# Will this change to a Trainium2 kernel pass its check?

The kernel runs 3 model parts in a row (ast, sdxl, stablelm) on the 8 cores of one Trainium2 chip. It is written with Tile and Bass and kept as a source tree under src/, which a build step joins into one file. The check builds it, runs it in the instruction-level simulator with the race detector on, and compares the outputs with a reference. The source before the change passes.

## The change

~~~diff
--- a/src/ast/attention.py
+++ b/src/ast/attention.py
@@ -18,7 +18,7 @@
     tally.wait(nc.vector, mark)
     bias, banks = p.wide_of("b_o", i), k.arena.banks[4:6]
     seeds = [seed(k, bank, n, (0, p.x[:, at : at + n], bias[:, at : at + n])) for (_, _, at, n), bank in zip(PIECES, banks)]
-    k.stream.window(10, k.exchange.left("mix_last"))
+    k.stream.window(19, k.exchange.left("mix_last"))
     filler()
     project(k, p, f"ast{i}_o", p.mix_in, PIECES, banks, seeds, HEADS.phases(p.got), meanwhile)
 
--- a/src/ast/config.py
+++ b/src/ast/config.py
@@ -4,6 +4,7 @@
 CHUNKS = 6
 OWN_BLOCKS = 12
 DOWN = 6
+UP = 3
 PIECES = (("", 0, 0, 384), ("", 384, 384, 384))
 NORM_BANKS = ((0, 2, False), (2, 3, True), (3, 5, False), (5, 6, True))
 EPS = 1e-5
--- a/src/ast/layer.py
+++ b/src/ast/layer.py
@@ -28,7 +28,7 @@
         else:
             qkv(k, p, i, x, lambda: (memory.turn(k, sdxl), k.warm(2, k.arena.banks[2])))
         v_bias = lambda u, i=i: p.cols.by_layer("b_v", i, u)[:HEAD]
-        attend(k, p, HEADS, window=31, v_bias=v_bias)
+        attend(k, p, HEADS, windows=(22, 0), v_bias=v_bias)
         if i == 0:
             more_loads()
             out(k, p, i, lambda: k.warm(4, k.arena.banks[3]), lambda: k.warm(2, k.arena.banks[3]))
--- a/src/ast/mlp.py
+++ b/src/ast/mlp.py
@@ -1,4 +1,4 @@
-from src.ast.config import CHUNKS, DOWN, EPS, NORM_BANKS, OWN_BLOCKS, PIECES
+from src.ast.config import CHUNKS, DOWN, EPS, NORM_BANKS, OWN_BLOCKS, PIECES, UP
 from src.common.dims import OWN, P
 from src.common.mlp import Mlp, Norm, hid_ready, hidden, seeds, share
 from src.common.residual import accumulate, settle
@@ -16,7 +16,8 @@
         bias=lambda name, m: cols.get(("b_up", i), m),
         wide=(f"b_down{i}", p.wide_of("b_down", i)),
         norm=norm,
-        entry=lambda name, m: (f"ast{i}_up", m, m == OWN_BLOCKS - 1),
+        entry=lambda name, m, j: (f"ast{i}_up{j // UP}", j % UP, m),
+        done=lambda name, m: [f"ast{i}_up{n}" for n in range(CHUNKS // UP) if m == OWN_BLOCKS - 1],
         windows=dict(pair=(21, 29)[i]),
     )
     share(k, p, norm, p.x, filler)
--- a/src/ast/plan.py
+++ b/src/ast/plan.py
@@ -1,4 +1,4 @@
-from src.ast.config import CHUNKS, DOWN, HEADS, LAYERS, OWN_BLOCKS, WIDTH
+from src.ast.config import CHUNKS, DOWN, HEADS, LAYERS, OWN_BLOCKS, UP, WIDTH
 from src.common.heads import HeadRows, V_COLS
 from src.common.arena import KEPT, KEPT_PLAN, SHARED, SHARED_PLAN
 from src.common.consts import Columns
@@ -50,8 +50,8 @@
         of = lambda key: k.ins[f"ast_w_{key}"][i]
         out.append(Entry(f"ast{i}_kq", CHUNKS, Grouped(of("k"), GROUP), Grouped(of("q"), GROUP)))
         out.append(Entry(f"ast{i}_v", CHUNKS, Grouped(of("v"), GROUP)))
-        out.append(Entry(f"ast{i}_up", CHUNKS, rows(of("up"), 0, CHUNKS)))
         out.append(Entry(f"ast{i}_o", CHUNKS, HeadRows(of("o"), HEADS)))
+        out += [Entry(f"ast{i}_up{n}", UP, rows(of("up"), UP * n, UP)) for n in range(CHUNKS // UP)]
         out += [Entry(f"ast{i}_down{n}", DOWN, rows(of("down"), DOWN * n, DOWN)) for n in range(OWN_BLOCKS // DOWN)]
     return out
 class Plan:
@@ -87,5 +87,5 @@
         first = [Side("x", lambda: k.side("x", self.x_in[:], k.ins["ast_x"][:, :]), 1536)]
         w = weights(k)
         wide = [Side(f"ast_wide{i}{key}", lambda i=i, key=key: self.load_wide(k, i, (key,)), 1536) for i in range(LAYERS) for key in WIDE_KEYS]
-        return first + w[0:4] + wide[0:2] + w[4:8] + memory + w[8:10] + wide[2:4] + w[10:]
+        return first + w[0:3] + wide[0:2] + w[3:9] + memory + w[9:10] + wide[2:4] + w[10:]
 
--- a/src/common/attend.py
+++ b/src/common/attend.py
@@ -1,17 +1,17 @@
 from src.common.dims import ACTF, ALU, AXIS, BF16, DIE, HEAD, P, SCALE, UNIT
 from src.common.heads import by_chunk, mix_plan
 from src.common.tally import Slot
-def attend(k, p, heads, window, before=None, gelu=True, v_bias=None):
+def attend(k, p, heads, windows, before=None, gelu=True, v_bias=None):
     ex, nc = k.exchange, k.nc
     att = Attention(k, heads, p)
-    k.stream.ahead = 4
-    k.stream.window(window, ex.left("v"))
-    k.stream.ahead = 3
+    k.stream.window(windows[0], ex.left("v"))
     def after_unit(u):
         ex.drain("k0", "k", "v")
         for tally in (k.act, k.dve):
             tally.wait(nc.gpsimd, tally.at)
         last = u == heads.units - 1
+        if u == 1:
+            k.stream.window(windows[1], ex.left(heads.arrival(0)))
         ex.send(heads.arrival(u), mix_plan(heads, u, p.mixT, p.mix_in), distances=range(DIE))
         if last:
             n = ex.sent("past").at // 8
--- a/src/common/mlp.py
+++ b/src/common/mlp.py
@@ -6,9 +6,9 @@
         self.eps, self.gain, self.shift, self.banks = eps, gain, shift, banks
         self.groups, self.lands_on, self.layer_norm = groups, lands_on, layer_norm
 class Mlp:
-    def __init__(self, layer, chunks, blocks, gated, bias, wide, norm, entry, windows):
+    def __init__(self, layer, chunks, blocks, gated, bias, wide, norm, entry, done, windows):
         self.layer, self.chunks, self.blocks, self.gated = layer, chunks, blocks, gated
-        self.bias, self.wide, self.groups, self.norm, self.entry, self.windows = bias, wide, norm.groups, norm, entry, windows
+        self.bias, self.wide, self.groups, self.norm, self.entry, self.done, self.windows = bias, wide, norm.groups, norm, entry, done, windows
         self.width = chunks * P
 def share(k, p, c, x, filler=None, buffer=None):
     nc, ex = k.nc, k.exchange
@@ -36,6 +36,9 @@
     tally, mark = p.x_mark
     tally.wait(k.nc.vector, mark)
     return [seed(k, bank, n, (0, p.x[:, at : at + n], c.wide[1][:, at : at + n])) for (_, _, at, n), bank in zip(pieces, banks)]
+def weights(k, c, name, m, j):
+    entry, chunk, block = c.entry(name, m, j)
+    return k.stream.use(entry)[:, chunk, block * P : (block + 1) * P]
 def hidden(k, p, c, between={}):
     nc, banks = k.nc, k.arena.banks
     unit, p.hid_marks = 0, {}
@@ -47,12 +50,10 @@
         tally.wait(nc.tensor, mark)
         for m, i in first:
             bank = banks[len(names) * m + i]
-            entry, block, _ = c.entry(names[i], m)
-            w = k.stream.use(entry)
             if n == 0:
                 bank.claim(nc.tensor)
             ins = nc.tensor.matmul(
-                bank.ap[:, :OWN], lhsT=w[:, j, block * P : (block + 1) * P], rhs=p.hT_all[:, 0, j, :], start=n == 0, stop=n == len(p.h_ready) - 1
+                bank.ap[:, :OWN], lhsT=weights(k, c, names[i], m, j), rhs=p.hT_all[:, 0, j, :], start=n == 0, stop=n == len(p.h_ready) - 1
             )
             if n == len(p.h_ready) - 1:
                 together[m, i] = k.pe.tick(ins)
@@ -72,8 +73,6 @@
             out = p.hid[:, m, cols]
             for i, name in enumerate(names):
                 bank = banks[(len(names) * unit + i) % 6]
-                entry, block, last = c.entry(name, m)
-                w = k.stream.use(entry)
                 if slots == (0,) and (m, i) in together:
                     mark = together[m, i]
                 else:
@@ -81,14 +80,15 @@
                     for j in range(c.chunks):
                         ins = nc.tensor.matmul(
                             bank.ap[:, : n * OWN].rearrange("p (r n) -> p r n", r=n),
-                            lhsT=w[:, j, block * P : (block + 1) * P],
+                            lhsT=weights(k, c, name, m, j),
                             rhs=p.hT_all[:, slots[0] : slots[-1] + 1, j, :],
                             start=j == 0,
                             stop=j == c.chunks - 1,
                         )
                     mark = k.pe.tick(ins)
-                if last and slots is c.groups[-1][0]:
-                    k.stream.release(entry, mark)
+                if slots is c.groups[-1][0]:
+                    for entry in c.done(name, m):
+                        k.stream.release(entry, mark)
                 bias, src = c.bias(name, m), bank.ap[:, : n * OWN]
                 if i == 0:
                     act = p.acts[unit % 2] if c.gated else None
--- a/src/sdxl/layer.py
+++ b/src/sdxl/layer.py
@@ -9,7 +9,7 @@
     p.x_mark = x_mark
     qkv(k, p, y0)
     gather()
-    attend(k, p, HEADS, window=39, before=lambda: memory.send(k, p), gelu=False)
+    attend(k, p, HEADS, windows=(13, 13), before=lambda: memory.send(k, p), gelu=False)
 def rest(k, p, y0, after_share, steps, meanwhile):
     p.load_wide(k, ("b_co", "b_down"))
     memory.clear_q2(k, p)
--- a/src/sdxl/mlp.py
+++ b/src/sdxl/mlp.py
@@ -24,7 +24,8 @@
         bias=lambda name, m: cols.get(f"b_{name}", m),
         wide=("sdxl_b_down", p.wide_of("b_down")),
         norm=norm,
-        entry=lambda name, m: (f"sdxl_{name}{m // 5}", m % 5, m % 5 == 4),
+        entry=lambda name, m, j: (f"sdxl_{name}{m // 5}", j, m % 5),
+        done=lambda name, m: [f"sdxl_{name}{m // 5}"] if m % 5 == 4 else [],
         windows={"die": 34, 25: 25},
     )
     tally, mark = p.got["past"]
--- a/src/sdxl/self_attention.py
+++ b/src/sdxl/self_attention.py
@@ -32,7 +32,7 @@
                 yield a - at, y0[:, a % WRAP : a % WRAP + z - a], bias[:, a:z]
     seeds = [seed(k, bank, cols, *sources(at, cols)) for (_, _, at, cols), bank in zip(PIECES, banks)]
     k.stream.ahead = 5
-    k.stream.window(52, k.exchange.left("mix_last"))
+    k.stream.window(65, k.exchange.left("mix_last"))
     ex.sent("y0").wait(nc.scalar, ex.sent("y0").at)
     project(k, p, "sdxl_o", p.mix_in, PIECES, banks, seeds, HEADS.phases(p.got))
 
~~~

## Review

The change splits the weight entry ast{i}_up into two entries of three chunks, reorders the load list and moves the stream windows. The first question is where the weight stream is defined: which lines hold window, use, release and ahead?

~~~text
$ grep -rnE 'stream\.|class .*Stream|def window|def use|def release|ahead' src
src/sdxl/self_attention.py:21:    k.stream.window(13, k.exchange.left("die_b"))
src/sdxl/self_attention.py:34:    k.stream.ahead = 5
src/sdxl/self_attention.py:35:    k.stream.window(52, k.exchange.left("mix_last"))
src/sdxl/mlp.py:32:    k.stream.ahead = 4
src/sdxl/mlp.py:37:    k.stream.ahead = 5
src/sdxl/mlp.py:38:    k.stream.window(17, (k.pe, k.pe.at))
src/sdxl/mlp.py:55:                w = k.stream.use(f"sdxl_down{m // 5}")
src/sdxl/mlp.py:74:        k.stream.release(f"sdxl_down{i}")
src/sdxl/memory.py:40:    w = k.stream.use("sdxl_ck")
src/sdxl/memory.py:49:    k.stream.release("sdxl_ck", m)
src/sdxl/memory.py:56:    w = k.stream.use("sdxl_cv")
src/sdxl/memory.py:61:    k.stream.release("sdxl_cv", m)
src/sdxl/cross_attention.py:13:        w = k.stream.use(f"sdxl_cq{half}")
src/sdxl/cross_attention.py:23:        k.stream.release(f"sdxl_cq{half}", m)
src/sdxl/cross_attention.py:121:    k.stream.window(52)
src/schedule.py:30:        k.stream.add(stream_order(k, a, s, q))
src/schedule.py:31:        k.stream.window(9)
src/schedule.py:62:    print("loads outside the windows:", k.stream.late)
src/common/stream.py:21:class Stream:
src/common/stream.py:28:        self.ahead = 3
src/common/stream.py:34:    def use(self, name, eng=None):
src/common/stream.py:42:    def use_chunk(self, name, c):
src/common/stream.py:47:    def release(self, name, mark=None):
src/common/stream.py:49:    def window(self, kilobytes, *after):
src/common/stream.py:84:        if len(self.steps) >= self.ahead:
src/common/stream.py:85:            tally, mark = self.steps[-self.ahead]
src/common/mlp.py:51:            w = k.stream.use(entry)
src/common/mlp.py:64:            k.stream.window(c.windows[got], k.exchange.left(got))
src/common/mlp.py:71:                k.stream.window(c.windows[unit])
src/common/mlp.py:76:                w = k.stream.use(entry)
src/common/mlp.py:91:                    k.stream.release(entry, mark)
src/common/attend.py:7:    k.stream.ahead = 4
src/common/attend.py:8:    k.stream.window(window, ex.left("v"))
src/common/attend.py:9:    k.stream.ahead = 3
src/common/qkv.py:42:            k.stream.release(f"{s.layer}_v")
src/common/qkv.py:48:    k.stream.release(f"{s.layer}_kq")
src/common/qkv.py:62:        w = k.stream.use_chunk(f"{s.layer}_kq", c)
src/common/qkv.py:69:        w = k.stream.use_chunk(f"{s.layer}_v", c)
src/common/qkv.py:73:    w = k.stream.use(f"{s.layer}_kq")
src/common/qkv.py:97:    w = k.stream.use(f"{s.layer}_v")
(50 lines in all)
~~~

The stream class starts at line 21 of src/common/stream.py, with window at line 49 and ahead used at line 84. The question for this file is how window, use and release place loads in SBUF and what orders them against readers.

~~~text
$ cat -n src/common/stream.py | sed -n '1,80p'
1	from src.common.arena import RING
2	from src.common.dims import P
3	from src.common.tally import Tally
4	STEP = 3200
5	AHEAD = 5
6	class Entry:
7	    def __init__(self, name, chunks, *sources):
8	        self.name, self.chunks, self.sources, cols = name, chunks, [], 0
9	        for src in sources:
10	            self.sources.append((cols, src.shape[-1], src))
11	            cols += src.shape[-1]
12	        self.cols = cols
13	        self.bytes = 2 * chunks * cols
14	        self.offset = self.ap = None
15	        self.steps = []
16	        self.marks = []
17	        self.freed = None
18	class Side:
19	    def __init__(self, name, emit, size):
20	        self.name, self.emit, self.bytes = name, emit, size
21	class Stream:
22	    def __init__(self, k):
23	        self.k, self.nc, self.eng = k, k.nc, k.nc.sync
24	        self.sems = [Tally(k.tc, f"load{i}") for i in range(2 * AHEAD)]
25	        self.queue, self.resident, self.by_name, self.late = [], [], {}, []
26	        self.head = 0
27	        self.steps = []
28	        self.ahead = 3
29	    def add(self, items):
30	        self.queue += items
31	        for e in items:
32	            assert e.name not in self.by_name, e.name
33	            self.by_name[e.name] = e
34	    def use(self, name, eng=None):
35	        e = self.by_name[name]
36	        while e.ap is None:
37	            self.late.append(self.queue[0].name)
38	            assert self._next(), f"{name}: the ring is too small for this order"
39	        for tally, mark in e.marks:
40	            tally.wait(eng or self.nc.tensor, mark)
41	        return e.ap
42	    def use_chunk(self, name, c):
43	        e = self.by_name[name]
44	        end, tally, mark = next(s for s in e.steps if s[0] > c)
45	        tally.wait(self.nc.tensor, mark)
46	        return e.ap[:, c, :]
47	    def release(self, name, mark=None):
48	        self.by_name[name].freed = self.k.pe.at if mark is None else mark
49	    def window(self, kilobytes, *after):
50	        left = 1024 * kilobytes
51	        while self.queue and self.queue[0].bytes <= left:
52	            size = self.queue[0].bytes
53	            for tally, mark in after:
54	                tally.wait(self.eng, mark)
55	            if not self._next():
56	                return
57	            left -= size
58	    def _next(self):
59	        e = self.queue[0]
60	        if isinstance(e, Side):
61	            self.queue.pop(0)
62	            e.emit()
63	            return True
64	        at = self.head if self.head + e.bytes <= RING else 0
65	        over = [r for r in self.resident if r.offset < at + e.bytes and r.offset + r.bytes > at]
66	        if any(r.freed is None for r in over):
67	            return False
68	        self.queue.pop(0)
69	        for r in over:
70	            self.k.pe.wait(self.eng, r.freed)
71	        self.resident = [r for r in self.resident if r not in over] + [e]
72	        e.offset = at
73	        flat = self.k.arena.ring[:, at // 2 : at // 2 + e.bytes // 2]
74	        e.ap = flat.rearrange("p (c m) -> p c m", c=e.chunks)
75	        step = min([max(1, STEP // (2 * e.cols)), *(src.group for _, _, src in e.sources if isinstance(src, Grouped))])
76	        for c in range(0, e.chunks, step):
77	            part = slice(c, min(c + step, e.chunks))
78	            self._step([(e.ap[p, c, at : at + n], ap) for at, n, src in e.sources for p, c, ap in parts(src, part)])
79	            e.steps.append((part.stop, *self.steps[-1]))
80	        e.marks = self.steps[-AHEAD:]
~~~

Lines 34 to 80 of src/common/stream.py showed that _next refuses a place over an unreleased resident, waits on each released one with the pe tally, and keeps the last AHEAD step marks, so release marks guard the ring. The diff changes release and use order in the shared MLP. This part asks how hidden in src/common/mlp.py uses entries between its windows, so that a release mark can be tied to the last reader.

~~~text
$ cat -n src/common/mlp.py | sed -n '1,80p'
1	from src.common.dims import ACTF, ALU, OWN, P
2	from src.common.norm import layer_norm
3	from src.common.residual import seed
4	class Norm:
5	    def __init__(self, eps, gain, shift, banks, groups, lands_on=(), **layer_norm):
6	        self.eps, self.gain, self.shift, self.banks = eps, gain, shift, banks
7	        self.groups, self.lands_on, self.layer_norm = groups, lands_on, layer_norm
8	class Mlp:
9	    def __init__(self, layer, chunks, blocks, gated, bias, wide, norm, entry, windows):
10	        self.layer, self.chunks, self.blocks, self.gated = layer, chunks, blocks, gated
11	        self.bias, self.wide, self.groups, self.norm, self.entry, self.windows = bias, wide, norm.groups, norm, entry, windows
12	        self.width = chunks * P
13	def share(k, p, c, x, filler=None, buffer=None):
14	    nc, ex = k.nc, k.exchange
15	    buffer = p.hT_all if buffer is None else buffer
16	    out = buffer[:, 0]
17	    for eng in (nc.vector, nc.scalar):
18	        for _, name in c.groups[1:]:
19	            ex.sent(name).wait(eng, ex.sent(name).at)
20	        if p.h_pair_read:
21	            p.h_pair_read[0].wait(eng, p.h_pair_read[1])
22	    p.h_ready = layer_norm(k, x, c.eps, c.banks, c.gain, c.shift, out=out, filler=filler, **c.layer_norm)
23	    for tally in (k.dve, k.act):
24	        tally.wait(nc.gpsimd, tally.at)
25	    if c.lands_on:
26	        ex.drain(*c.lands_on)
27	    src = out.rearrange("p c n -> p (c n)")
28	    to_slot = lambda me, to: [(src, buffer[:, me ^ to].rearrange("p c n -> p (c n)"))]
29	    for slots, name in c.groups[1:]:
30	        for slot in slots:
31	            ex.send(name, to_slot, distances=(slot,))
32	    for _, name in c.groups[1:]:
33	        p.got[name] = ex.got(name)
34	def seeds(k, p, c, pieces, banks):
35	    k.loaded(c.wide[0], k.nc.vector)
36	    tally, mark = p.x_mark
37	    tally.wait(k.nc.vector, mark)
38	    return [seed(k, bank, n, (0, p.x[:, at : at + n], c.wide[1][:, at : at + n])) for (_, _, at, n), bank in zip(pieces, banks)]
39	def hidden(k, p, c, between={}):
40	    nc, banks = k.nc, k.arena.banks
41	    unit, p.hid_marks = 0, {}
42	    names = ("gate", "up") if c.gated else ("up",)
43	    k.warm(1, banks[5])
44	    together = {}
45	    first = [(m, i) for m in range(6 // len(names)) for i in range(len(names))]
46	    for n, (j, tally, mark) in enumerate(p.h_ready):
47	        tally.wait(nc.tensor, mark)
48	        for m, i in first:
49	            bank = banks[len(names) * m + i]
50	            entry, block, _ = c.entry(names[i], m)
51	            w = k.stream.use(entry)
52	            if n == 0:
53	                bank.claim(nc.tensor)
54	            ins = nc.tensor.matmul(
55	                bank.ap[:, :OWN], lhsT=w[:, j, block * P : (block + 1) * P], rhs=p.hT_all[:, 0, j, :], start=n == 0, stop=n == len(p.h_ready) - 1
56	            )
57	            if n == len(p.h_ready) - 1:
58	                together[m, i] = k.pe.tick(ins)
59	    for slots, got in c.groups:
60	        if got:
61	            tally, mark = p.got[got]
62	            tally.wait(nc.tensor, mark)
63	        if c.windows.get(got):
64	            k.stream.window(c.windows[got], k.exchange.left(got))
65	        n = len(slots)
66	        cols = slice(slots[0] * OWN, (slots[-1] + 1) * OWN)
67	        for m in range(c.blocks):
68	            if unit in between:
69	                between[unit]()
70	            if unit in c.windows:
71	                k.stream.window(c.windows[unit])
72	            out = p.hid[:, m, cols]
73	            for i, name in enumerate(names):
74	                bank = banks[(len(names) * unit + i) % 6]
75	                entry, block, last = c.entry(name, m)
76	                w = k.stream.use(entry)
77	                if slots == (0,) and (m, i) in together:
78	                    mark = together[m, i]
79	                else:
80	                    bank.claim(nc.tensor)
~~~

Hazards to follow are a reader of an evicted ring entry, an unreleased blocker, a stale step mark and a left count met early. The shared attend gains a second window at u == 1. This part asks what is sent before it and which engines run beside it.

~~~text
$ cat -n src/common/attend.py | sed -n '1,75p'
1	from src.common.dims import ACTF, ALU, AXIS, BF16, DIE, HEAD, P, SCALE, UNIT
2	from src.common.heads import by_chunk, mix_plan
3	from src.common.tally import Slot
4	def attend(k, p, heads, window, before=None, gelu=True, v_bias=None):
5	    ex, nc = k.exchange, k.nc
6	    att = Attention(k, heads, p)
7	    k.stream.ahead = 4
8	    k.stream.window(window, ex.left("v"))
9	    k.stream.ahead = 3
10	    def after_unit(u):
11	        ex.drain("k0", "k", "v")
12	        for tally in (k.act, k.dve):
13	            tally.wait(nc.gpsimd, tally.at)
14	        last = u == heads.units - 1
15	        ex.send(heads.arrival(u), mix_plan(heads, u, p.mixT, p.mix_in), distances=range(DIE))
16	        if last:
17	            n = ex.sent("past").at // 8
18	            ex.send("past", lambda me, to: [(k.ident[:32, 0:1], k.token[:, n : n + 1])], distances=(DIE,))
19	            p.got["past"] = ex.got("past")
20	    ready = [(k.pool, p.ones), *p.k_marks]
21	    for eng in (nc.scalar, nc.vector):
22	        for name in heads.arrivals():
23	            ex.sent(name).wait(eng, ex.sent(name).at)
24	    if before:
25	        before()
26	    att.run(ready, p, after_unit, v_bias)
27	    for name in heads.arrivals():
28	        p.got[name] = ex.got(name)
29	    if gelu:
30	        nc.scalar.preload_act_table(ACTF.Gelu_apprx_tanh)
31	class Attention:
32	    def __init__(self, k, heads, p):
33	        self.k, self.h = k, heads
34	        self.Q, self.K, self.V, self.mixT, self.PT, self.mixn = p.Q, p.K, p.V, p.mixT, p.PT, p.mixn
35	        b = k.arena.banks
36	        self.s_banks, self.t_banks, self.a_bank, self.r_bank = b[0:4], b[4:6], b[6], b[7]
37	        self.turn_bank = Slot(self.r_bank.ap[:HEAD])
38	        self.turn_bank.credits = list(self.r_bank.credits)
39	        self.nm2, self.nmb, self.recs = p.maxima
40	        self.maxima, self.rows, self.row_read, self.t_marks, self.norm_marks = {}, {}, {}, {}, {}
41	        self.scored = self.exps = 0
42	    def run(self, ready, p, after_unit, v_bias):
43	        self.far_k, self.far_v, self.after_unit, self.v_bias = (p.got["k0"], p.got["k"]), p.got["v"], after_unit, v_bias
44	        self.q_marks, self.v_marks = p.q_marks, p.v_marks
45	        for tally, mark in ready:
46	            tally.wait(self.k.nc.tensor, mark)
47	        last = self.last = self.h.units - 1
48	        steps = [(u, tb, half) for u in range(1, last + 1) for tb in range(3) for half in range(2)]
49	        def scores(n=1):
50	            for step in steps[:n]:
51	                self.score(*step)
52	            del steps[:n]
53	        for half in range(2):
54	            for tb in range(3):
55	                self.half(tb, half)
56	                self.k.warm(1, self.a_bank, 4 * P if (half, tb) == (0, 2) else 2 * P)
57	        scores(2)
58	        self.row(0, 0)
59	        self.block(0, 0, 0)
60	        self.row(0, 1)
61	        self.block(0, 0, 1)
62	        scores(1)
63	        self.block(0, 1, 0)
64	        scores(1)
65	        self.row(0, 2)
66	        self.block(0, 1, 1)
67	        self.block_values(0, 0, self.a_bank)
68	        scores(1)
69	        self.block(0, 2, 0)
70	        scores(1)
71	        self.block(0, 2, 1)
72	        self.block_values(0, 1, self.a_bank)
73	        scores(2)
74	        self.row(1)
75	        scores(1)
~~~

The windows of attend wait on ex.left of a name. This part asks where left, sent, got and send are defined.

~~~text
$ grep -rnE 'def (left|sent|send|got|drain|arrival|side|loaded|phases|memory_items|wide_of|load_wide)|Side\(|KEPT_BYTES|AHEAD' src
src/sdxl/mlp.py:76:def send_slot(k, p, slot):
src/sdxl/plan.py:58:    def wide_of(self, key):
src/sdxl/plan.py:63:    def memory_items(self, k):
src/sdxl/plan.py:65:            Side("mem", lambda: k.side("mem", self.mem[:], k.ins["sdxl_mem"][:, :]), 4096),
src/sdxl/plan.py:68:    def load_wide(self, k, keys):
src/sdxl/memory.py:66:def send(k, p):
src/common/arena.py:32:KEPT_BYTES = 34176
src/common/arena.py:33:SHARED = KEPT + KEPT_BYTES
src/common/core.py:31:    def side(self, name, out, in_, queue=None):
src/common/core.py:35:    def loaded(self, name, *engines):
src/common/stream.py:5:AHEAD = 5
src/common/stream.py:24:        self.sems = [Tally(k.tc, f"load{i}") for i in range(2 * AHEAD)]
src/common/stream.py:80:        e.marks = self.steps[-AHEAD:]
src/common/exchange.py:15:    def sent(self, name):
src/common/exchange.py:19:    def left(self, name):
src/common/exchange.py:21:    def send(self, name, plan, distances=range(CORES), ends=None):
src/common/exchange.py:61:    def got(self, name):
src/common/exchange.py:63:    def drain(self, *names):
src/common/qkv.py:51:def send(k, p, name, plan, tallies=None):
src/common/heads.py:10:    def arrival(self, unit):
src/common/heads.py:12:    def arrivals(self):
src/common/heads.py:14:    def phases(self, got):
src/ast/plan.py:80:    def wide_of(self, key, layer, cols=WIDTH):
src/ast/plan.py:82:    def load_wide(self, k, i, keys=WIDE_KEYS):
src/ast/plan.py:87:        first = [Side("x", lambda: k.side("x", self.x_in[:], k.ins["ast_x"][:, :]), 1536)]
src/ast/plan.py:89:        wide = [Side(f"ast_wide{i}{key}", lambda i=i, key=key: self.load_wide(k, i, (key,)), 1536) for i in range(LAYERS) for key in WIDE_KEYS]
src/stablelm/output.py:55:def send_rows(k, p, rows, parts, dies):
~~~

Lines 49 to 60 of src/common/stream.py showed that window stops before an entry larger than the remaining budget, so order and sizes both matter. This part asks for the names, chunk counts and column counts of the sdxl entries.

~~~text
$ cat -n src/sdxl/plan.py | sed -n '1,75p'
1	from src.common.arena import KEPT, KEPT_PLAN, SHARED, SHARED_PLAN
2	from src.common.consts import Columns
3	from src.common.dims import BF16, DIE, F32, HEAD, OWN, P, UNIT
4	from src.common.heads import HeadRows
5	from src.common.stream import Entry, Grouped, Side, rows
6	from src.common.tally import Slot
7	from src.sdxl.config import CHUNKS, HEADS, MEM, MEM_CHUNKS, OWN_BLOCKS, OWN_KV, WIDTH
8	COLUMN_KEYS = ("g_a", "b_a", "g_c", "b_c", "g_m", "b_m", "b_gate", "b_up")
9	WIDE_KEYS = ("b_o", "b_co", "b_down")
10	def halves(k, key):
11	    w = k.ins[f"sdxl_w_{key}"]
12	    return [Entry(f"sdxl_{key}{i}", CHUNKS, rows(w, 0, CHUNKS, 640 * i, 640)) for i in range(2)]
13	def memory_weights(k):
14	    return [Entry(f"sdxl_{key}", MEM_CHUNKS, Grouped(k.ins[f"sdxl_w_{key}"], MEM_CHUNKS)) for key in ("ck", "cv")]
15	def weights(k):
16	    k_q_v = [rows(k.ins[f"sdxl_w_{key}"], 0, CHUNKS) for key in "kqv"]
17	    out = [Entry("sdxl_kq", CHUNKS, *k_q_v[:2]), Entry("sdxl_v", CHUNKS, k_q_v[2])]
18	    out += [Entry(f"sdxl_o{i}", CHUNKS, HeadRows(k.ins["sdxl_w_o"], HEADS, 640 * i, 640)) for i in range(2)]
19	    for key in ("cq", "co"):
20	        out += halves(k, key)
21	    for i in range(2):
22	        for key in ("gate", "up"):
23	            out.append(Entry(f"sdxl_{key}{i}", CHUNKS, rows(k.ins[f"sdxl_w_{key}"], 0, CHUNKS, 640 * i, 640)))
24	    out += [Entry(f"sdxl_down{i}", 5, rows(k.ins["sdxl_w_down"], 5 * i, 5)) for i in range(2)]
25	    return out
26	class Plan:
27	    def __init__(self, k, ast):
28	        a = k.arena
29	        self.got = ast.got
30	        self.cols = self.columns(k)
31	        self.x = a.kept("x", [OWN, WIDTH], F32, tag="sdxl_x")
32	        self.y1 = a.kept("x", [OWN, WIDTH], BF16, tag="sdxl_y1")
33	        self.wide = a.kept("wide", [OWN, len(WIDE_KEYS) - 1, WIDTH], BF16, tag="sdxl_wide")
34	        self.b_down = a.kept("b_down", [OWN, WIDTH], BF16)
35	        self.hTq, self.h_pair_read = a.shared("sdxl_hTq", [P, DIE, CHUNKS, OWN], BF16), None
36	        self.Q, self.K, self.V, self.PT, self.mixn, self.mix_in = ast.Q, ast.K, ast.V, ast.PT, ast.mixn, ast.mix_in
37	        self.maxima = ast.maxima
38	        self.mixT = a.shared("mixT", [P, 3 * UNIT], BF16, tag="sdxl_mixT")
39	        self.mem = a.shared("mem", [MEM, MEM_CHUNKS * P], BF16)
40	        self.memT = a.kept("memT", [P, MEM_CHUNKS, MEM], BF16)
41	        self.k_own = a.kept("kvc", [P, 2, MEM], BF16, tag="k_own")
42	        self.v_own = a.put("v_own", [MEM, OWN_KV], BF16, KEPT + KEPT_PLAN["kvc"][0] + 512)
43	        self.KTc = a.shared("KTc", [P, CHUNKS, MEM], BF16)
44	        self.Vs = a.shared("Vs", [MEM, WIDTH], BF16)
45	        self.Vc = a.shared("Vc", [MEM, 2 * CHUNKS, HEAD + 2], BF16)
46	        self.onehot = a.kept("onehot", [P, 4, P], BF16)
47	        self.q2 = a.shared("q2", [P, CHUNKS, 2, OWN], BF16)
48	        self.nmc = a.kept("nmc", [OWN, 2 * CHUNKS], BF16)
49	        self.nmcT = a.kept("nmcT", [P, 3, 2 * OWN], BF16)
50	        self.PTc = a.shared("PTc", [P, 2 * CHUNKS, OWN], BF16)
51	        self.mix_tok = a.shared("mix_tok", [OWN, 2 * CHUNKS, HEAD], BF16)
52	        self.rec = a.kept("stats", [OWN, 2 * CHUNKS], F32, tag="sdxl_rec")
53	        self.hT_all = a.shared("hT_all", [P, 4, CHUNKS, OWN], BF16)
54	        self.acts = [Slot(a.shared(f"act{i}", [P, UNIT], BF16)[:]) for i in range(2)]
55	        self.hid = a.shared("hid", [P, OWN_BLOCKS, 4 * OWN], BF16)
56	        self.part = a.shared("sdxl_part", [P, 3, WIDTH], BF16)
57	        self.sums_in = a.shared("sums_in", [OWN, 4, WIDTH], BF16)
58	    def wide_of(self, key):
59	        return self.b_down[:] if key == "b_down" else self.wide[:, WIDE_KEYS.index(key), :]
60	    def columns(self, k):
61	        parts = [(key, k.ins[f"sdxl_{key}"][:]) for key in COLUMN_KEYS]
62	        return Columns(k, "sdxl", KEPT + KEPT_PLAN["cols"][0] + 480, parts, SHARED + SHARED_PLAN["scratch"][0] + 512)
63	    def memory_items(self, k):
64	        return [
65	            Side("mem", lambda: k.side("mem", self.mem[:], k.ins["sdxl_mem"][:, :]), 4096),
66	            *memory_weights(k),
67	        ]
68	    def load_wide(self, k, keys):
69	        k.dve.wait(k.nc.sync, k.dve.at)
70	        for key in keys:
71	            k.side(f"sdxl_{key}", self.wide_of(key), k.ins[f"sdxl_{key}"][:].partition_broadcast(OWN))
~~~

Sdxl attend now makes sync wait on left of arrival(0). The question is how src/common/exchange.py builds left, sent and drain, and which semaphores the names share.

~~~text
$ cat -n src/common/exchange.py | sed -n '1,80p'
1	from concourse import bass
2	from src.common.chip import ARMS, ENGINES, FAR, NEAR, place_of, rank_of
3	from src.common.dims import CORES, DIE
4	from src.common.tally import Tally
5	PORTS = 32
6	class Exchange:
7	    def __init__(self, k):
8	        self.k, self.nc = k, k.nc
9	        self.arrivals, self.departures = {}, {}
10	        self.due = {}
11	    def arrived(self, name):
12	        if name not in self.arrivals:
13	            self.arrivals[name] = Tally(self.k.tc, f"arrived_{name}")
14	        return self.arrivals[name]
15	    def sent(self, name):
16	        if name not in self.departures:
17	            self.departures[name] = Tally(self.k.tc, f"sent_{name}")
18	        return self.departures[name]
19	    def left(self, name):
20	        return self.sent(name), self.sent(name).at
21	    def send(self, name, plan, distances=range(CORES), ends=None):
22	        ends = ends or (lambda d: name)
23	        near, far = [d for d in distances if d < DIE], [d for d in distances if d >= DIE]
24	        if far:
25	            groups = ((NEAR, near), (FAR, far))
26	        elif len(near) > 1:
27	            groups = ((NEAR, near[0::2]), (FAR, near[1::2]))
28	        else:
29	            groups = ((NEAR, near), (FAR, near))
30	        for d in distances:
31	            self.arrived(ends(d))
32	            self.due[ends(d)] = self.due.get(ends(d), 0) + ENGINES * sum(d in group for _, group in groups)
33	        counts, idle = set(), []
34	        for arm in self.nc.gpsimd.switch_core_id(n=ARMS):
35	            me = rank_of(arm)
36	            transfers = []
37	            for mask, group in groups:
38	                pieces = []
39	                for d in group:
40	                    moves = plan(me, me ^ d)
41	                    end = dict(write_sem=self.arrived(ends(d)).sem, **place_of(arm, me ^ d))
42	                    moves = [m for src, dst in moves for m in cut(src, dst)]
43	                    if near == [d]:
44	                        moves = split(moves)[groups.index((mask, group))]
45	                    elif mask == FAR:
46	                        moves = moves[len(moves) // 2 :] + moves[: len(moves) // 2]
47	                    pieces += [([src], [bass.Dst(dst, **end)]) for src, dst in moves]
48	                if pieces:
49	                    transfers.append(bass.RemoteDMATransfer(dma_engine_mask=mask, pieces=pieces))
50	            if transfers:
51	                self.nc.gpsimd.remote_dma_fused(transfers, local_sem=self.sent(name).sem)
52	                counts.add(ENGINES * len(transfers))
53	            else:
54	                idle.append(rank_of(arm))
55	        assert len(counts) == 1, (name, counts)
56	        if idle:
57	            for arm in self.nc.gpsimd.switch_core_id(n=ARMS):
58	                if rank_of(arm) in idle:
59	                    self.nc.gpsimd.sem_inc(self.sent(name).sem, max(counts))
60	        self.sent(name).expect(counts.pop())
61	    def got(self, name):
62	        return self.arrived(name), self.arrived(name).expect(self.due.pop(name))
63	    def drain(self, *names):
64	        for name, tally in self.departures.items():
65	            if not names or name in names:
66	                tally.wait(self.nc.gpsimd, tally.at)
67	def split(moves):
68	    pairs = len(moves) // 2 * 2
69	    out = [moves[0:pairs:2], moves[1:pairs:2]]
70	    for src, dst in moves[pairs:]:
71	        half = src.shape[0] // 2
72	        out[0].append((src[:half], dst[:half]))
73	        out[1].append((src[half:], dst[half:]))
74	    return out
75	def cut(src, dst):
76	    side = dst if "SB" in str(dst.space) else src
77	    first, n = side.start_partition(), side.shape[0]
78	    edges = [0] + [e for e in range(1, n) if (first + e) % PORTS == 0] + [n]
79	    return [(src[a:z], dst[a:z]) for a, z in zip(edges, edges[1:])]
~~~

The hazard on the left count depends on the names of the arrivals. This part asks for them in src/common/heads.py.

~~~text
$ cat -n src/common/heads.py | sed -n '1,60p'
1	from src.common.dims import DIE, HEAD, OWN, P, UNIT
2	V_COLS = HEAD + 2
3	QUARTER = P // DIE
4	class Heads:
5	    def __init__(self, units):
6	        self.units = units
7	    def spot(self, rank, unit):
8	        rank, pairs = rank % DIE, self.units // 2
9	        return (DIE * pairs + rank // 2, rank % 2) if unit == self.units - 1 else (pairs * rank + unit // 2, unit % 2)
10	    def arrival(self, unit):
11	        return "mix_last" if unit == self.units - 1 else f"mix{unit // 2}"
12	    def arrivals(self):
13	        return list(dict.fromkeys(self.arrival(u) for u in range(self.units)))
14	    def phases(self, got):
15	        chunks = {}
16	        for unit in range(self.units):
17	            chunks.setdefault(self.arrival(unit), set()).update(self.spot(rank, unit)[0] for rank in range(DIE))
18	        return [(sorted(c), got[name]) for name, c in chunks.items()]
19	    def mix_col(self, unit):
20	        return UNIT * (unit // 2)
21	    def mix_rows(self, unit):
22	        return slice(HEAD, P) if unit % 2 else slice(0, HEAD)
23	class HeadRows:
24	    def __init__(self, w, heads, col=0, cols=None):
25	        cols = cols or w.shape[-1]
26	        self.shape, self.heads = (P, 2 * heads.units, cols), heads
27	        self.ap = w[:, col : col + cols]
28	    def parts(self, chunks):
29	        pairs, first = self.heads.units // 2, chunks.start
30	        assert chunks.stop == first + 2
31	        if first == DIE * pairs:
32	            late = self.ap.rearrange("(q r x) m -> r x q m", q=2, r=2)[:, (self.heads.units - 1) * HEAD :]
33	            return [(slice(half * HEAD, (half + 1) * HEAD), chunks, late[half]) for half in range(2)]
34	        by_rank = self.ap.rearrange("(r x) m -> x r m", r=DIE)
35	        if pairs == 1:
36	            return [(slice(0, P), chunks, by_rank[:P, first : first + 2])]
37	        return [(slice(0, P), chunks, by_rank[: 2 * P, first // 2].rearrange("(j p) m -> p j m", j=2))]
38	def by_chunk(ap, first=0, slots=DIE):
39	    return ap.rearrange("p (c s t) -> p s c t", s=DIE, t=QUARTER)[:, first : first + slots]
40	def far_plan(units, K=None, V=None):
41	    def plan(me, to):
42	        if K is not None:
43	            flat = lambda half: K[0:HEAD, half, units, :].rearrange("p u t -> p (u t)")
44	        else:
45	            flat = lambda half: V[:, half, units, :, :].rearrange("p u c e -> p (u c e)")
46	        return [(flat(0), flat(1))]
47	    return plan
48	def mix_plan(h, unit, mixT, mix_in):
49	    def plan(me, to):
50	        (chunk, half), at = h.spot(me, unit), h.mix_col(unit) + OWN * (me ^ to)
51	        return [(mixT[h.mix_rows(unit), at : at + OWN], mix_in[half * HEAD : (half + 1) * HEAD, chunk, :])]
52	    return plan
53	def token_runs(rank, first=0, count=OWN, at=None):
54	    start = OWN * rank + first if at is None else at
55	    out, done = [], 0
56	    while done < count:
57	        chunk, p = divmod(start + done, P)
58	        n = min(count - done, P - p)
59	        out.append((first + done, n, chunk, p))
60	        done += n
~~~

Lines 10 to 11 of src/common/heads.py give units 0 and 1 the one name mix0, and lines 15 to 20 and 51 of src/common/exchange.py give each name one departure tally. Sync would then wait at a count that the send of unit 1 also raises. The question is how src/common/tally.py emits a wait and tracks what an engine has already seen.

~~~text
$ cat -n src/common/tally.py | sed -n '1,60p'
1	class Tally:
2	    def __init__(self, tc, name):
3	        self.sem = tc.alloc_semaphore(name)
4	        self.at = 0
5	        self.seen = {}
6	    def tick(self, ins, by=1):
7	        ins.then_inc(self.sem, by)
8	        self.at += by
9	        return self.at
10	    def expect(self, by):
11	        self.at += by
12	        return self.at
13	    def wait(self, eng, mark):
14	        if mark > self.seen.get(eng.engine, 0):
15	            eng.wait_ge(self.sem, mark)
16	            self.seen[eng.engine] = mark
17	class Slot:
18	    def __init__(self, ap):
19	        self.ap = ap
20	        self.credits = []
21	    def claim(self, eng):
22	        for tally, mark in self.credits:
23	            tally.wait(eng, mark)
24	        self.credits = []
25	    def give(self, tally, mark=None):
26	        self.credits.append((tally, tally.at if mark is None else mark))
~~~

The bytes of the sdxl entries decide whether the window of 13 emits its wait. This part asks for the sdxl values of CHUNKS and HEADS.

~~~text
$ cat -n src/sdxl/config.py | sed -n '1,25p'
1	from src.common.heads import Heads
2	WIDTH = 1280
3	CHUNKS = 10
4	OWN_BLOCKS = 10
5	MEM = 128
6	MEM_CHUNKS = 16
7	OWN_KV = 160
8	NORM_BANKS = ((0, 3, False), (3, 5, True), (5, 8, False), (8, 10, True))
9	Y0_BANKS = ((0, 2, False), (2, 3, True), (3, 4, False), (4, 6, True))
10	EPS = 1e-5
11	HEADS = Heads(5)
12	PIECES = tuple((str(i // 2), 320 * (i % 2), 320 * i, 320) for i in range(4))
~~~

The send of unit 1 runs on gpsimd after waits on act and dve. This part asks when after_unit runs and whether any act or dve step in the unit waits for the departure of unit 0.

~~~text
$ cat -n src/common/attend.py | sed -n '75,154p'
75	        scores(1)
76	        for u in range(1, last):
77	            self.chunk(u, 0)
78	            scores()
79	            self.before_last(u - 1)
80	            self.chunk(u, 1)
81	            self.finish(u - 1)
82	            scores()
83	            self.chunk(u, 2)
84	            scores()
85	            self.chunk(u, 3)
86	            scores()
87	            self.chunk(u, 4)
88	            scores()
89	            self.values(u, 0)
90	            self.values(u, 1)
91	            self.row(u + 1)
92	            self.chunk(u, 5)
93	            self.values(u, 2)
94	            self.turn(u - 1)
95	            self.values(u, 3)
96	            scores()
97	        self.block(last, 0, 0)
98	        self.before_last(last - 1)
99	        self.block(last, 0, 1)
100	        self.finish(last - 1)
101	        self.block(last, 1, 0)
102	        self.block_values(last, 0, self.s_banks[0])
103	        self.block(last, 1, 1)
104	        self.turn(last - 1)
105	        self.block(last, 2, 0)
106	        self.block_values(last, 1, self.s_banks[1])
107	        self.block(last, 2, 1)
108	        self.block_turn((0, 1), self.turn_bank, False)
109	        self.block_values(last, 2, self.s_banks[2])
110	        self.block_turn((2,), self.s_banks[3], True)
111	        self.r_bank.credits += self.turn_bank.credits
112	    def query(self, u, tb):
113	        tally, mark = self.q_marks[u]
114	        tally.wait(self.k.nc.tensor, mark)
115	        return self.Q[:, u * UNIT + tb * P : u * UNIT + (tb + 1) * P]
116	    def half(self, tb, half):
117	        k, nc = self.k, self.k.nc
118	        bank = self.s_banks[(3 * half + tb) % 4]
119	        if half == 1:
120	            self.far_k[0][0].wait(nc.tensor, self.far_k[0][1])
121	        q = self.query(0, tb)
122	        bank.claim(nc.tensor)
123	        k.pe.wait(nc.vector, k.pe.tick(nc.tensor.matmul(bank.ap[:, :UNIT], lhsT=q, rhs=self.K[:, half, 0, :], start=True, stop=True)))
124	        k.dve.tick(nc.vector.tensor_reduce(self.nm2[:, 0, tb, half : half + 1], bank.ap[:, :UNIT], axis=AXIS.X, op=ALU.max, negate=True))
125	        bank.give(k.dve)
126	        if half == 1:
127	            k.dve.wait(nc.vector, k.dve.at)
128	            nm = self.nm2[:, 0, tb]
129	            self.maxima[0, tb] = k.dve.tick(nc.vector.tensor_tensor(self.nmb[:, 0, tb : tb + 1], nm[:, 0:1], nm[:, 1:2], op=ALU.min))
130	    def score(self, u, tb, half):
131	        k, nc = self.k, self.k.nc
132	        self.scored += half == 0
133	        first = 2 * (self.scored % 2)
134	        pair, q = self.s_banks[first : first + 2], self.query(u, tb)
135	        pair[half].claim(nc.tensor)
136	        if half == 1:
137	            self.far_k[1][0].wait(nc.tensor, self.far_k[1][1])
138	        ins = nc.tensor.matmul(pair[half].ap[:, :UNIT], lhsT=q, rhs=self.K[:, half, u, :], start=True, stop=True)
139	        if half == 0:
140	            return
141	        k.pe.wait(nc.vector, k.pe.tick(ins))
142	        if u >= 2:
143	            k.pe.wait(nc.vector, self.row_read[u - 2])
144	        src = k.arena.psum[:, first : first + 2, :UNIT]
145	        self.maxima[u, tb] = k.dve.tick(nc.vector.tensor_reduce(self.nmb[:, u % 2, tb : tb + 1], src, axis=AXIS.XY, op=ALU.max, negate=True))
146	        for bank in pair:
147	            bank.give(k.dve)
148	    def row(self, u, block=None):
149	        k, nc = self.k, self.k.nc
150	        blocks = range(3) if block is None else (block,)
151	        k.dve.wait(nc.tensor, self.maxima[u, blocks[-1]])
152	        self.r_bank.claim(nc.tensor)
153	        out = self.r_bank.ap[HEAD : HEAD + 1]
154	        for tb in blocks:
~~~

The act and dve waits of after_unit are the waits of src/common/attend.py lines 12 and 13, and lines 76 to 94 show the unit order; none of the lines read waits for the departure of unit 0 before unit 1. The rest of attend.py that still matters is turn and its call of after_unit. This part asks whether the part that ends unit 1 waits for anything of unit 0's send.

~~~text
$ cat -n src/common/attend.py | sed -n '195,274p'
195	            self.far_v[0].wait(self.k.nc.tensor, self.far_v[1])
196	    def sum(self, u, tb, c, out, start, stop):
197	        lhsT, v = self.PT[u % 2].ap[:, c, tb * P : (tb + 1) * P], self.V[:, c // 3, u, c % 3, : HEAD + 1]
198	        return self.k.nc.tensor.matmul(out, lhsT=lhsT, rhs=v, start=start, stop=stop, skip_group_check=True)
199	    def values(self, u, c):
200	        k, n = self.k, HEAD + 1
201	        if c == 0:
202	            self.a_bank.claim(k.nc.tensor)
203	        k.act.wait(k.nc.tensor, self.t_marks[u, c])
204	        for tb in range(3):
205	            ins = self.sum(u, tb, c, self.a_bank.ap[:, tb * n : (tb + 1) * n], (c, tb) == (0, 0), c == 5)
206	        if c == 5:
207	            self.summed(u, ins)
208	    def block_values(self, u, tb, bank):
209	        k, n = self.k, HEAD + 1
210	        col = tb * n if u == 0 else 0
211	        if u or tb == 0:
212	            bank.claim(k.nc.tensor)
213	        for half in range(2):
214	            self.wait_values(half == 1)
215	            k.act.wait(k.nc.tensor, self.t_marks[u, tb, half])
216	            for c in range(3 * half, 3 * half + 3):
217	                ins = self.sum(u, tb, c, bank.ap[:, col : col + n], c == 0, c == 5)
218	        if u == 0 and tb == 2:
219	            self.summed(u, ins)
220	        elif u:
221	            m = k.pe.tick(ins)
222	            if tb == 2:
223	                self.PT[u % 2].give(k.pe)
224	            self.divide(u, m, bank, slice(tb, tb + 1))
225	    def summed(self, u, ins):
226	        m = self.k.pe.tick(ins)
227	        self.PT[u % 2].give(self.k.pe)
228	        self.divide(u, m, self.a_bank, slice(0, 3))
229	    def before_last(self, u):
230	        if u:
231	            self.values(u, 4)
232	    def finish(self, u):
233	        if u:
234	            self.values(u, 5)
235	        else:
236	            self.block_values(0, 2, self.a_bank)
237	    def divide(self, u, mark, bank, blocks):
238	        k, nc, count = self.k, self.k.nc, blocks.stop - blocks.start
239	        k.pe.wait(nc.vector, mark)
240	        sums = bank.ap[:, : count * (HEAD + 1)].rearrange("t (b n) -> t b n", b=count)
241	        rec = self.recs[:, u % 2, blocks]
242	        k.dve.wait(nc.vector, k.dve.tick(nc.vector.reciprocal(rec, sums[:, :, HEAD])))
243	        mixn = self.mixn[u % 2]
244	        mixn.claim(nc.vector)
245	        wide = rec.unsqueeze(2).to_broadcast([P, count, HEAD])
246	        k.dve.tick(nc.vector.tensor_tensor(mixn.ap[:, blocks], sums[:, :, :HEAD], wide, op=ALU.mult))
247	        bank.give(k.dve)
248	        self.norm_marks[u] = k.dve.at
249	    def turn(self, u):
250	        k, nc = self.k, self.k.nc
251	        k.dve.wait(nc.tensor, self.norm_marks[u])
252	        self.turn_bank.claim(nc.tensor)
253	        out, mixn = self.turn_bank.ap.bitcast(BF16), self.mixn[u % 2]
254	        for tb in range(3):
255	            ins = nc.tensor.transpose(out[:, tb * P : (tb + 1) * P], mixn.ap[:, tb, :], k.ident[:])
256	        m = k.pe.tick(ins)
257	        mixn.give(k.pe)
258	        self.place(u, m, by_chunk(out[:, :UNIT]), slice(0, 3), self.turn_bank, u >= self.last - 2)
259	        self.after_unit(u)
260	    def block_turn(self, blocks, bank, done):
261	        k, nc, u = self.k, self.k.nc, self.last
262	        k.dve.wait(nc.tensor, self.norm_marks[u])
263	        bank.claim(nc.tensor)
264	        out, mixn = bank.ap.bitcast(BF16)[:HEAD], self.mixn[u % 2]
265	        for tb in blocks:
266	            ins = nc.tensor.transpose(out[:, tb * P : (tb + 1) * P], mixn.ap[:, tb, :], k.ident[:])
267	        m = k.pe.tick(ins)
268	        span = slice(blocks[0], blocks[-1] + 1)
269	        self.place(u, m, by_chunk(out[:, :UNIT])[:, :, span], span, bank, done)
270	        if done:
271	            mixn.give(k.pe)
272	            self.after_unit(u)
273	    def place(self, u, mark, src, chunks, bank, on_dve):
274	        k, nc = self.k, self.k.nc
~~~

Lines 249 to 259 of src/common/attend.py call after_unit from turn, and no wait in them is for the departure of unit 0; lines 273 and on, place, were only begun.

## Verdict

1. The change splits each ast up entry in two, moves loads, and adds a window at u == 1 in attend.
2. Ring: _next (src/common/stream.py 65-70) refuses unreleased residents and waits on released marks. In src/common/mlp.py the new done releases both halves at the last block of the last group, after their final matmuls. The first pass and later groups both select through weights, which waits on each half's marks (src/common/stream.py 39-40).
3. Step marks: a 1536-column entry of 3 chunks takes 3 steps, within the 5 marks kept.
4. Departure count: heads.py 10-11 gives units 0 and 1 the name mix0, and exchange.py 15-20 and 51 give it one semaphore. Before, the windows of attend and of both out functions waited on left("v") and left("mix_last"). Now sdxl attend with windows=(13, 13) makes sync wait for the count after unit 0, and gpsimd then sends unit 1 on that semaphore. after_unit waits for k0, k, v, act and dve, not for mix0, and nothing read orders the sync wait before that send. Increments of either send can meet the wait. Sdxl entries are 12800 bytes or less, within 13312, so the wait is emitted. With ast, windows[1] is 0 and no wait arises.
5. This weighs most: a semaphore race.

Forecast: semaphore race.

## The check

~~~text
tile_stack_ast_sdxl_stablelm.py: 37 modules, 2658 lines
E   concourse.bass_interp.WorkerRaceCondition: Worker process crashed during simulation: 1 (exit code 1), 2 (exit code 1), 3 (exit code 1), 4 (exit code 1), 5 (exit code 1), 6 (exit code 1), 7 (exit code 1), 8 (exit code 1)
E   Worker 1 raised bass_rust.SemaphoreRace: Pool (I-12216) increments semaphore 134 from 80 to 96 and is not ordered after SP (I-12196)'s wait for it >= 80, which can be met by Pool (I-11872) (incremented it to 80) and also by this update: on hardware the wait may pass after either.
E   (The other workers' errors are in this exception's `raised`, and on stderr.)
1 failed
~~~

## Finding the cause

The check named semaphore 134 with unit 1's send raising it from 80 to 96 beside an SP wait for 80: the mix0 wait is reported. The question is which lines of src use the arrival names, mix0 and the exchange sends, to see whether a later waiting count is safe.

~~~text
$ grep -rnE 'arrival\(|arrivals\(|mix_last|mix0|exchange\.(left|send)|ex\.(left|send)|lands_on=|sent\("' src
src/sdxl/self_attention.py:21:    k.stream.window(13, k.exchange.left("die_b"))
src/sdxl/self_attention.py:35:    k.stream.window(65, k.exchange.left("mix_last"))
src/sdxl/self_attention.py:36:    ex.sent("y0").wait(nc.scalar, ex.sent("y0").at)
src/sdxl/layer.py:23:    k.exchange.send("y1", lambda me, to: [(p.y1[:, :], y1_all[me * OWN : (me + 1) * OWN, :])] if to == 0 else [])
src/sdxl/mlp.py:17:        lands_on=("k0", "k", "v", *HEADS.arrivals(), "memory", "past"),
src/sdxl/mlp.py:80:    k.exchange.send("sums", lambda me, to: moves, distances=(slot,), ends=lambda d: f"sums{d}")
src/sdxl/memory.py:68:    k.exchange.send("memory", lambda me, to: key_moves(p, me) + value_moves(p, me))
src/sdxl/cross_attention.py:118:    for name in HEADS.arrivals():
src/common/mlp.py:5:    def __init__(self, eps, gain, shift, banks, groups, lands_on=(), **layer_norm):
src/common/mlp.py:31:            ex.send(name, to_slot, distances=(slot,))
src/common/mlp.py:65:            k.stream.window(c.windows[got], k.exchange.left(got))
src/common/attend.py:7:    k.stream.window(windows[0], ex.left("v"))
src/common/attend.py:14:            k.stream.window(windows[1], ex.left(heads.arrival(0)))
src/common/attend.py:15:        ex.send(heads.arrival(u), mix_plan(heads, u, p.mixT, p.mix_in), distances=range(DIE))
src/common/attend.py:17:            n = ex.sent("past").at // 8
src/common/attend.py:18:            ex.send("past", lambda me, to: [(k.ident[:32, 0:1], k.token[:, n : n + 1])], distances=(DIE,))
src/common/attend.py:22:        for name in heads.arrivals():
src/common/attend.py:27:    for name in heads.arrivals():
src/common/qkv.py:54:    k.exchange.send(name, plan, distances=(DIE,))
src/common/qkv.py:108:        sent = k.exchange.sent("v")
src/common/heads.py:10:    def arrival(self, unit):
src/common/heads.py:11:        return "mix_last" if unit == self.units - 1 else f"mix{unit // 2}"
src/common/heads.py:12:    def arrivals(self):
src/common/heads.py:13:        return list(dict.fromkeys(self.arrival(u) for u in range(self.units)))
src/common/heads.py:17:            chunks.setdefault(self.arrival(unit), set()).update(self.spot(rank, unit)[0] for rank in range(DIE))
src/ast/layer.py:46:    k.exchange.send("y0", lambda me, to: [(p.y0[:, :], y0_all[me * OWN : (me + 1) * OWN, :])] if to == 0 else [])
src/ast/mlp.py:38:        ex.sent("sum").wait(eng, ex.sent("sum").at)
src/ast/mlp.py:64:    ex.send("sum", lambda me, to: [(flat(p.part[:]), flat(p.sums_in[:]))], distances=(1,))
src/ast/attention.py:21:    k.stream.window(19, k.exchange.left("mix_last"))
src/stablelm/output.py:7:    k.exchange.send(f"lm_mix{b}", lambda me, to: [(p.mixT[:, b, :], p.mix_all[:, me % DIE, b, :])], distances=range(DIE))
src/stablelm/output.py:62:    k.exchange.send(f"lm_y{rows}", plan, distances=range(*dies))
src/stablelm/layer.py:57:    k.stream.window(17, k.exchange.left("lm_h"))
src/stablelm/inputs.py:15:        ex.send("lm_h", lambda me, to: [(flat(p.hT[:]), flat(p.hT_all[:, me % DIE]))], distances=(d,))
src/stablelm/inputs.py:41:    ex.send("lm_x", plan, distances=range(DIE))
src/stablelm/heads.py:94:    ex.send(name, lambda me, to: [(flat(src), flat(dst))] if me < DIE else [], distances=(DIE,))
~~~

The printed output names one worker's error in full. This part asks whether check.log holds other SemaphoreRace, RaceCondition or late load lines from the same run.

~~~text
$ grep -rnE 'SemaphoreRace|RaceCondition|loads outside|raised|increments semaphore' check.log
30:bass_rust.SemaphoreRace: Pool (I-12216) increments semaphore 134 from 80 to 96 and is not ordered after SP (I-12196)'s wait for it >= 80, which can be met by Pool (I-11872) (incremented it to 80) and also by this update: on hardware the wait may pass after either.
44:bass_rust.SemaphoreRace: Pool (I-12208) increments semaphore 134 from 80 to 96 and is not ordered after SP (I-12196)'s wait for it >= 80, which can be met by Pool (I-11864) (incremented it to 80) and also by this update: on hardware the wait may pass after either.
58:bass_rust.SemaphoreRace: Pool (I-12210) increments semaphore 134 from 80 to 96 and is not ordered after SP (I-12196)'s wait for it >= 80, which can be met by Pool (I-11866) (incremented it to 80) and also by this update: on hardware the wait may pass after either.
72:bass_rust.SemaphoreRace: Pool (I-12212) increments semaphore 134 from 80 to 96 and is not ordered after SP (I-12196)'s wait for it >= 80, which can be met by Pool (I-11868) (incremented it to 80) and also by this update: on hardware the wait may pass after either.
86:bass_rust.SemaphoreRace: Pool (I-12220) increments semaphore 134 from 80 to 96 and is not ordered after SP (I-12196)'s wait for it >= 80, which can be met by Pool (I-11876) (incremented it to 80) and also by this update: on hardware the wait may pass after either.
100:bass_rust.SemaphoreRace: Pool (I-12222) increments semaphore 134 from 80 to 96 and is not ordered after SP (I-12196)'s wait for it >= 80, which can be met by Pool (I-11878) (incremented it to 80) and also by this update: on hardware the wait may pass after either.
114:bass_rust.SemaphoreRace: Pool (I-12218) increments semaphore 134 from 80 to 96 and is not ordered after SP (I-12196)'s wait for it >= 80, which can be met by Pool (I-11874) (incremented it to 80) and also by this update: on hardware the wait may pass after either.
128:bass_rust.SemaphoreRace: Pool (I-12214) increments semaphore 134 from 80 to 96 and is not ordered after SP (I-12196)'s wait for it >= 80, which can be met by Pool (I-11870) (incremented it to 80) and also by this update: on hardware the wait may pass after either.
142:E   concourse.bass_interp.WorkerRaceCondition: Worker process crashed during simulation: 1 (exit code 1), 2 (exit code 1), 3 (exit code 1), 4 (exit code 1), 5 (exit code 1), 6 (exit code 1), 7 (exit code 1), 8 (exit code 1)
143:E   Worker 1 raised bass_rust.SemaphoreRace: Pool (I-12216) increments semaphore 134 from 80 to 96 and is not ordered after SP (I-12196)'s wait for it >= 80, which can be met by Pool (I-11872) (incremented it to 80) and also by this update: on hardware the wait may pass after either.
144:E   (The other workers' errors are in this exception's `raised`, and on stderr.)
~~~

The window in after_unit stands before the send in the diff. This part asks for its exact lines in the changed src/common/attend.py.

~~~text
$ cat -n src/common/attend.py | sed -n '4,30p'
4	def attend(k, p, heads, windows, before=None, gelu=True, v_bias=None):
5	    ex, nc = k.exchange, k.nc
6	    att = Attention(k, heads, p)
7	    k.stream.window(windows[0], ex.left("v"))
8	    def after_unit(u):
9	        ex.drain("k0", "k", "v")
10	        for tally in (k.act, k.dve):
11	            tally.wait(nc.gpsimd, tally.at)
12	        last = u == heads.units - 1
13	        if u == 1:
14	            k.stream.window(windows[1], ex.left(heads.arrival(0)))
15	        ex.send(heads.arrival(u), mix_plan(heads, u, p.mixT, p.mix_in), distances=range(DIE))
16	        if last:
17	            n = ex.sent("past").at // 8
18	            ex.send("past", lambda me, to: [(k.ident[:32, 0:1], k.token[:, n : n + 1])], distances=(DIE,))
19	            p.got["past"] = ex.got("past")
20	    ready = [(k.pool, p.ones), *p.k_marks]
21	    for eng in (nc.scalar, nc.vector):
22	        for name in heads.arrivals():
23	            ex.sent(name).wait(eng, ex.sent(name).at)
24	    if before:
25	        before()
26	    att.run(ready, p, after_unit, v_bias)
27	    for name in heads.arrivals():
28	        p.got[name] = ex.got(name)
29	    if gelu:
30	        nc.scalar.preload_act_table(ACTF.Gelu_apprx_tanh)
~~~

The grep showed that line 15 of src/common/attend.py is the send that uses heads.arrival, and the race lines of check.log all name semaphore 134 with 80 and 96. The question is whether placing the window after the send of unit 1 clears the race and leaves the rest passing.

The message names semaphore 134: a Pool send raises it from 80 to 96 and is not ordered after an SP wait for 80. The semaphore is the departure tally of mix0, one for units 0 and 1 (src/common/heads.py line 11, src/common/exchange.py lines 15 to 20). Each send adds 16, the step from 80 to 96: two sends in each ast layer give 64, and sdxl unit 0 gives 80. Line 14 of src/common/attend.py, added by the change, reads left(heads.arrival(0)) at u == 1 before line 15 sends unit 1. Sync therefore waits for 80 while gpsimd issues that send with no order between them, so the increments of either send can meet the wait. With ast, windows[1] is 0 and nothing is emitted.

~~~diff
--- a/src/common/attend.py
+++ b/src/common/attend.py
@@ -10,9 +10,9 @@
         for tally in (k.act, k.dve):
             tally.wait(nc.gpsimd, tally.at)
         last = u == heads.units - 1
+        ex.send(heads.arrival(u), mix_plan(heads, u, p.mixT, p.mix_in), distances=range(DIE))
         if u == 1:
             k.stream.window(windows[1], ex.left(heads.arrival(0)))
-        ex.send(heads.arrival(u), mix_plan(heads, u, p.mixT, p.mix_in), distances=range(DIE))
         if last:
             n = ex.sent("past").at // 8
             ex.send("past", lambda me, to: [(k.ident[:32, 0:1], k.token[:, n : n + 1])], distances=(DIE,))
~~~

The sync wait becomes 96, the count after both mix0 sends, and the grep shows no further send of mix0 after sdxl attend, so this race should go. The load starts later, after unit 1 departs, and the kernel likely passes.

~~~text
tile_stack_ast_sdxl_stablelm.py: 37 modules, 2658 lines
Relative error of output 0 in the simulator: 3.936e-03
Relative error of output 1 in the simulator: 4.770e-03
Relative error of output 2 in the simulator: 5.050e-03
1 passed
~~~

The fix was run again with one part left out at a time (lines of the changed kernel):
- src/common/attend.py:13: needed; without it: E   KeyError: 'mix0'
- src/common/attend.py:15: needed; without it: E   concourse.bass_interp.WorkerRaceCondition: Worker process crashed during simulation: 1 (exit code 1), 2 (exit code 1), 3 (exit code 1), 4 (exit code 1), 5 (exit code 1), 6 (exit code 1), 7 (exit c

## Why

In src/common/attend.py the change called the stream window at u == 1 just before unit 1's send, with left(heads.arrival(0)). Line 11 of src/common/heads.py names units 0 and 1 both mix0, and src/common/exchange.py keeps one departure semaphore per name. In the sdxl attend, sync therefore waited for 80, the count after unit 0, while unit 1's send on gpsimd raised the same semaphore from 80 to 96 without being ordered after that wait. The check reported these counts as a SemaphoreRace on semaphore 134. With only that send moved above the window call, the check passed.

In these runs, a sync window wait on mix0 taken between the sdxl sends of units 0 and 1 failed; the source before the change, with no such wait, and the version waiting for the count after both sends passed.

Read before the verdict: src/common/stream.py:1-80, src/common/mlp.py:1-80, src/common/attend.py:1-75, src/sdxl/plan.py:1-75, src/common/exchange.py:1-80, src/common/heads.py:1-60, src/common/tally.py:1-60, src/sdxl/config.py:1-25, src/common/attend.py:75-154, src/common/attend.py:195-274.
